# Will this change to a Trainium2 kernel pass its check?

The kernel runs 3 model parts in a row (dinov, qwen, clip) on the 8 cores of one Trainium2 chip. It is written with Tile and Bass and kept as a source tree under src/, which a build step joins into one file. The check builds it, runs it in the instruction-level simulator with the race detector on, and compares the outputs with a reference. The source before the change passes.

## The change

~~~diff
--- a/src/main.py
+++ b/src/main.py
@@ -8,7 +8,8 @@
 from src.dinov.kernel import run as run_dinov
 from src.dinov.plan import plan as plan_dinov
 from src.dinov.common import input_shard_spec as spec_dinov
-from src.qwen.kernel import tile_qwen25_bias_two_layers_t640_kernel as run_qwen
+from src.qwen.kernel import run as run_qwen
+from src.qwen.plan import plan as plan_qwen
 from src.qwen.kernel import input_shard_spec as spec_qwen
 from src.clip.main import tile_clip_text_quick_two_layers_t640_kernel as run_clip
 from src.clip.main import input_shard_spec as spec_clip
@@ -40,13 +41,13 @@
     return x
 def tile_stack_dinov_qwen_clip_kernel(tc, ins, outs):
     exchange = Exchange(tc)
-    for i, (name, run, spec, shape) in enumerate(LAYERS):
-        mine = {k[len(name) + 1 :]: v for k, v in ins.items() if k.startswith(name + "_")}
-        if i:
-            mine["x"] = hand_on(tc, name, outs[i - 1], shape, spec().get("x"))
-            run(tc, mine, [outs[i]])
-        else:
-            with contextlib.ExitStack() as stack:
-                arena = Arena(tc, stack, [consts.plan(), plan_dinov()])
-                run(tc, arena.layers[name], exchange, consts.Consts(tc.nc, arena.layers["shared"]), mine, outs[i])
+    mine = {name: {k[len(name) + 1 :]: v for k, v in ins.items() if k.startswith(name + "_")} for name, *_ in LAYERS}
+    with contextlib.ExitStack() as stack:
+        arena = Arena(tc, stack, [consts.plan(), plan_dinov(), plan_qwen()])
+        shared = consts.Consts(tc.nc, arena.layers["shared"])
+        run_dinov(tc, arena.layers["dinov"], exchange, shared, mine["dinov"], outs[0])
+        mine["qwen"]["x"] = hand_on(tc, "qwen", outs[0], LAYERS[1][3], None)
+        run_qwen(tc, arena.layers["qwen"], exchange, shared, mine["qwen"], outs[1])
+    mine["clip"]["x"] = hand_on(tc, "clip", outs[1], LAYERS[2][3], None)
+    run_clip(tc, mine["clip"], [outs[2]])
 
--- a/src/qwen/attn.py
+++ b/src/qwen/attn.py
@@ -1,6 +1,7 @@
 from types import SimpleNamespace
+from src.common.consts import EPS
 from src.qwen.common import (
-    ACTF, ALU, BF16, CHUNKS, CT, D, E, EPS, F32, HQ, KT, NEG, N_CORES, OT, P, PT, ROWS, RP, RT, SCALE, T,
+    ACTF, ALU, BF16, CHUNKS, CT, D, E, F32, HQ, KT, NEG, N_CORES, OT, P, PT, ROWS, RP, RT, SCALE, T,
 )
 from src.qwen.sched import Need
 from src.qwen.comm import gather_h2, kv_exchange, kv_slots
@@ -12,16 +13,16 @@
 HEAT_TURN, HEAT_MIX = 3, 2
 def rstd_by_table(cx, name, total, n):
     nc = cx.nc
-    r = cx.work.tile([total.shape[0], n], F32, name=name, tag="rstd", bufs=2)
+    r = cx.tile("rstd", [total.shape[0], n], F32, name)
     nc.scalar.activation(out=r[:], in_=total, func=ACTF.Ln, scale=1.0 / D, bias=cx.eps[:total.shape[0], 0:1])
     nc.scalar.activation(out=r[:], in_=r[:], func=ACTF.Exp, scale=-0.5)
     return r[:]
 def rstd_by_pow(cx, name, total):
     nc = cx.nc
-    r = cx.work.tile([OT, 2], F32, name=name, tag="rcol", bufs=2)
+    r = cx.tile("rcol", [OT, 2], F32, name)
     nc.vector.tensor_scalar(out=r[:, 0:1], in0=total, scalar1=1.0 / D, scalar2=EPS, op0=ALU.mult, op1=ALU.add)
     nc.gpsimd.tensor_tensor(out=r[:, 1:2], in0=r[:, 0:1], in1=cx.mhalf[:], op=ALU.pow)
-    dg = cx.work.tile([OT, OT], F32, name=name + "_d", tag="rdiag", bufs=2)
+    dg = cx.tile("rdiag", [OT, OT], F32, name + "_d")
     nc.vector.tensor_scalar_mul(dg[:], cx.ident32[:OT, :OT], r[:, 1:2])
     yield 0, 1500
     ps = cx.bank(name + "_b", F32, 1, 0)
@@ -31,8 +32,8 @@
 def first_norm(cx, ch):
     nc = cx.nc
     xin = cx.xin[ch]
-    sq = cx.wts.tile([PT, D], BF16, name=f"sq{ch}", tag=f"wd{2 + ch}")
-    r = cx.work.tile([PT, 4], F32, name=f"r0_{ch}", tag="r0", bufs=2)
+    sq = cx.tile(f"sq{ch}", [PT, D], BF16)
+    r = cx.tile("r0", [PT, 4], F32, f"r0_{ch}")
     nc.scalar.activation(out=sq[:], in_=xin[:], func=ACTF.Square, accum_out=r[:, 0:1])
     nc.scalar.activation(out=r[:, 1:2], in_=r[:, 0:1], func=ACTF.Ln, scale=1.0 / D, bias=cx.eps[:PT])
     nc.scalar.activation(out=r[:, 2:3], in_=r[:, 1:2], func=ACTF.Exp, scale=-0.5)
@@ -42,12 +43,12 @@
         mm = nc.tensor.transpose(xps[:, k * PT:(k + 1) * PT], xin[:, k:D:KT], cx.ident[:PT, :PT])
     passed(cx, ("x", 0, ch, 0), mm)
     view = xps[:, :KT * PT].rearrange("p (k t) -> p k t", t=PT)
-    h1 = cx.work.tile([P, KT, PT], BF16, name=f"h1_0_{ch}", tag="h1", bufs=2)
+    h1 = cx.tile("h1", [P, KT, PT], BF16, f"h1_0_{ch}")
     for ks in (slice(0, 6), slice(6, 12)):
         nc.vector.tensor_tensor(out=h1[:, ks], in0=view[:, ks], in1=cx.gpk[:, ks].unsqueeze(2).to_broadcast([P, 6, PT]), op=ALU.mult)
     yield 1000, 300
-    tables = cx.work.tile([P, 3, PT], F32, name=f"tab{ch}", tag="tab", bufs=2)
-    inv = cx.work.tile([P, PT], BF16, name=f"inv{ch}", tag="inv", bufs=2)
+    tables = cx.tile("tab", [P, 3, PT], F32, f"tab{ch}")
+    inv = cx.tile("inv", [P, PT], BF16, f"inv{ch}")
     def finish():
         ps = cx.bank(f"ps_r{ch}", F32, 0, 0)
         for i in (1, 0):
@@ -67,7 +68,7 @@
     yield 400, 0
 def rstd_of(cx, x, name, by_table):
     nc = cx.nc
-    sq = cx.work.tile([P, KT, OT], BF16, name=name + "_sq", tag="osend", bufs=2)
+    sq = cx.tile("osend", [P, KT, OT], BF16, name + "_sq")
     nc.scalar.activation(out=sq[:], in_=x[:], func=ACTF.Square)
     yield 0, 800
     ps = cx.bank(name + "_ps", F32, 0 if by_table else 1, 0)
@@ -84,7 +85,7 @@
 def scaled(cx, out, x, r, gain, ks):
     nc = cx.nc
     n = ks.stop - ks.start
-    t = cx.work.tile([P, KT, OT], F32, name="nrm", tag="nrm", bufs=1)
+    t = cx.tile("nrm", [P, KT, OT], F32)
     nc.vector.tensor_tensor(out=t[:, ks], in0=x[:, ks], in1=r.unsqueeze(1).to_broadcast([P, n, OT]), op=ALU.mult)
     nc.vector.tensor_tensor(out=out, in0=t[:, ks], in1=gain[:, ks].unsqueeze(2).to_broadcast([P, n, OT]), op=ALU.mult)
 def later_norm(cx, l, ch):
@@ -101,7 +102,7 @@
     half = E // 2
     shape = [half, heads, PT]
     cos, sin = tables[:, 0].unsqueeze(1), tables[:, 1].unsqueeze(1)
-    a, b = (cx.work.tile([P, heads, PT], F32, name=n, tag=f"{n}{heads}", bufs=1) for n in ("ropea", "ropeb"))
+    a, b = (cx.tile(f"{n}{heads}", [P, heads, PT], F32, n) for n in ("ropea", "ropeb"))
     nc.vector.tensor_tensor(out=b[:half], in0=src[half:], in1=sin[half:].to_broadcast(shape), op=ALU.mult)
     nc.vector.tensor_tensor(out=b[half:], in0=src[:half], in1=sin[:half].to_broadcast(shape), op=ALU.mult)
     nc.vector.tensor_tensor(out=a[:], in0=src, in1=cos.to_broadcast([P, heads, PT]), op=ALU.mult)
@@ -131,7 +132,7 @@
     cx.drv.post("kv", l, ch, wait=WAIT_KV if l else 5000)
 def queries(cx, l, ch):
     nc, w, h1 = cx.nc, cx.w[l], cx.h1[ch]
-    qT = cx.work.tile([P, HQ, PT], BF16, name=f"qT{l}_{ch}", tag="qT", bufs=2)
+    qT = cx.tile("qT", [P, HQ, PT], BF16, f"qT{l}_{ch}")
     cx.qT[ch] = qT[:].rearrange("p h t -> p (h t)")
     for part in range(2):
         ps = cx.bank(f"ps_q{l}_{ch}_{part}", F32, l, ch)
@@ -156,24 +157,24 @@
         self.keys = self.n * CT
         self.blocks = [(at, min(P, self.keys - at)) for at in range(0, self.keys, P)]
         self.full = sum(size == P for at, size in self.blocks)
-        self.pT = cx.work.tile([P, T // P, ROWS], BF16, name=f"pT{l}_{ch}", tag="pT", bufs=1)
+        self.pT = cx.tile("pT", [P, T // P, ROWS], BF16, f"pT{l}_{ch}")
         self.p, self.top, self.max_of, self.s = {}, {}, {}, None
     def score(self, r):
         cx, nc, l, ch, n = self.cx, self.cx.nc, self.l, self.ch, self.n
         if n > 1 or r % 2 == 0:
-            self.s = cx.score.tile([P, CHUNKS, 512], F32, name=f"ps_s{l}_{ch}_{r}", tag="s")
+            self.s = cx.psum("s", [P, CHUNKS, 512], F32, f"ps_s{l}_{ch}_{r}")
         s = self.s if n > 1 else self.s[:, r % 2:r % 2 + 1]
         for c in range(n):
             mm = nc.tensor.matmul(s[:RP, c, :CT], cx.qT[ch][:, r * RP:(r + 1) * RP], cx.kT[:, c * CT:(c + 1) * CT], start=True, stop=True)
         passed(cx, ("s", l, ch, r), mm)
         mask = cx.mask[:, 0:r + 2:r + 1, :] if n > 1 else cx.mask[:, 1 + r:2 + r, :]
-        sm = cx.work.tile([RP, CHUNKS, CT], F32, name=f"sm{l}_{ch}_{r}", tag="sm", bufs=2)
-        self.top[r] = top = cx.work.tile([RP, 4], F32, name=f"top{l}_{ch}_{r}", tag="top", bufs=4)
+        sm = cx.tile("sm", [RP, CHUNKS, CT], F32, f"sm{l}_{ch}_{r}")
+        self.top[r] = top = cx.tile("top", [RP, 4], F32, f"top{l}_{ch}_{r}")
         if n == 1 and r % 2:
             cx.tc.declare_no_dep(mm.ins, self.max_of[r - 1].ins.name, reason="the two score tiles are on banks of their own")
         self.max_of[r] = nc.vector.tensor_tensor_reduce(out=sm[:, :n], in0=s[:RP, :n, :CT], in1=mask, scale=-SCALE, scalar=-2 * NEG,
                                        op0=ALU.add, op1=ALU.min, accum_out=top[:, 0:1])
-        self.p[r] = p = cx.work.tile([RP, T], BF16, name=f"p{l}_{ch}_{r}", tag="p", bufs=2)
+        self.p[r] = p = cx.tile("p", [RP, T], BF16, f"p{l}_{ch}_{r}")
         nc.scalar.activation(out=p[:, :self.keys], in_=sm[:, :n].rearrange("p c t -> p (c t)"), func=ACTF.Exp,
                              bias=top[:, 0:1], scale=-1.0, accum_out=top[:, 1:2])
     def normalize(self, r):
@@ -224,14 +225,14 @@
     ps = cx.bank(f"ps_mix{l}_{ch}", F32, l, ch)
     for b, (at, size) in enumerate(blocks):
         nc.tensor.matmul(ps[:, :ROWS], cx.v[:size, b, :], sx.pT[:size, b, :], start=b == 0, stop=b == len(blocks) - 1)
-    mix = cx.work.tile([P, HQ, PT], BF16, name=f"mix{l}_{ch}", tag="mix", bufs=2)
+    mix = cx.tile("mix", [P, HQ, PT], BF16, f"mix{l}_{ch}")
     nc.scalar.copy(mix[:].rearrange("p h t -> p (h t)"), ps[:, :ROWS])
     cx.mix[ch] = mix
     heat(cx, HEAT_MIX)
     yield 246 * len(blocks), 700
 def project(cx, l, ch):
     nc, w, mix = cx.nc, cx.w[l], cx.mix[ch]
-    send = cx.work.tile([P, KT, OT], BF16, name=f"osend{l}_{ch}", tag="osend", bufs=2)
+    send = cx.tile("osend", [P, KT, OT], BF16, f"osend{l}_{ch}")
     recv = cx.orecv[ch]
     x = cx.x[ch]
     for i in range(2):
@@ -251,7 +252,7 @@
 def ffn_input(cx, l, ch, by_table=False):
     r = yield from rstd_of(cx, cx.x[ch], f"n2_{l}_{ch}", by_table)
     n = cx.split[ch]
-    h2 = cx.work.tile([P, n, KT // n, OT], BF16, name=f"h2_{l}_{ch}", tag="h2", bufs=2)
+    h2 = cx.tile("h2", [P, n, KT // n, OT], BF16, f"h2_{l}_{ch}")
     every = cx.h2in[ch]
     for i in range(n):
         scaled(cx, h2[:, i], cx.x[ch], r, g_m(cx, l), slice(i * KT // n, (i + 1) * KT // n))
@@ -259,11 +260,11 @@
     cx.h2[ch] = lambda k: every[:, k * n // KT, :, k % (KT // n), :]
 def landing(cx, l, ch, pair):
     n = cx.split[ch] = 3 if l == ch == 0 else 1
-    cx.orecv[ch] = cx.work.tile([P, KT, OT], BF16, name=f"orecv{l}_{ch}", tag="orecv", bufs=2)
-    cx.h2in[ch] = cx.big.tile([P, n, N_CORES, KT // n, OT], BF16, name=f"h2all{l}_{ch}", tag="h2all", bufs=2)
+    cx.orecv[ch] = cx.tile("orecv", [P, KT, OT], BF16, f"orecv{l}_{ch}")
+    cx.h2in[ch] = cx.tile("h2all", [P, n, N_CORES, KT // n, OT], BF16, f"h2all{l}_{ch}")
     outs = [*kv_slots(cx, ch), cx.orecv[ch][:], *(cx.h2in[ch][:, i] for i in range(n))]
     if pair:
-        cx.h1in[ch] = cx.work.tile([P, 2, KT, OT], BF16, name=f"h1_{l}_{ch}", tag="h1", bufs=2)
+        cx.h1in[ch] = cx.tile("h1", [P, 2, KT, OT], BF16, f"h1_{l}_{ch}")
         outs.append(cx.h1in[ch][:, 1])
     return outs, 2 + n + pair
 def chain(cx, l, ch):
--- a/src/qwen/common.py
+++ b/src/qwen/common.py
@@ -17,7 +17,6 @@
 F = 8960 // N_CORES
 FT = 9
 SCALE = 0.088388348
-EPS = 1e-6
 NEG = -1.0e37
 def fw(m):
     return min(P, F - m * P)
--- a/src/qwen/ffn.py
+++ b/src/qwen/ffn.py
@@ -12,7 +12,7 @@
     return lambda k: t[:, k, at:at + fw(m)]
 def gate_up(cx, l, ch):
     nc, w, h2 = cx.nc, cx.w[l], cx.h2[ch]
-    hid = cx.big.tile([P, FT, CT], BF16, name=f"hid{l}_{ch}", tag="hid", bufs=1)
+    hid = cx.tile("hid", [P, FT, CT], BF16, f"hid{l}_{ch}")
     parts = range(KT // QUANTUM)
     both = ("gate", "up")
     order = [(m, which, part) for m in range(FT) for which in both for part in parts]
@@ -22,14 +22,14 @@
     for m, which, part in order:
         n, cols = fw(m), tile_cols(w, which, m)
         if part == 0:
-            banks[m, which] = cx.ffn.tile([P, 512], F32, name=f"ps_{which}{l}_{ch}_{m}", tag="f")
+            banks[m, which] = cx.psum("f", [P, 512], F32, f"ps_{which}{l}_{ch}_{m}")
         ps = banks[m, which][:n, :CT]
         for k in range(part * QUANTUM, (part + 1) * QUANTUM):
             mm = nc.tensor.matmul(ps, cols(k), h2(k), start=k == 0, stop=k == KT - 1)
             if k == 0 and which == "gate":
                 passed(cx, ("g", l, ch, m), mm)
         if part == parts[-1] and which == "gate":
-            th = ths[m] = cx.work.tile([P, CT], F32, name="th", tag="th", bufs=2)
+            th = ths[m] = cx.tile("th", [P, CT], F32)
             nc.scalar.activation(out=th[:n], in_=ps, func=ACTF.Tanh, scale=0.5)
             nc.vector.tensor_scalar(out=th[:n], in0=th[:n], scalar1=0.5, scalar2=0.5, op0=ALU.mult, op1=ALU.add)
             nc.vector.tensor_tensor(out=th[:n], in0=th[:n], in1=ps, op=ALU.mult)
@@ -43,13 +43,13 @@
     yin = cx.yin[ch]
     take = add_piece if l + 1 < LAYERS else finish_piece
     for i, (lo, hi) in enumerate(PIECES):
-        send = cx.big.tile([P, N_CORES, hi - lo, OT], BF16, name=f"ysend{l}_{ch}_{lo}", tag="ysend", bufs=2)
+        send = cx.tile("ysend", [P, N_CORES, hi - lo, OT], BF16, f"ysend{l}_{ch}_{lo}")
         for m in range(lo, hi):
             if solo:
                 solo_down_tile(cx, l, ch, m, send, m - lo)
                 yield FT * 164, 0
                 continue
-            ps = cx.ffn.tile([P, 512], F32, name=f"ps_y{l}_{ch}_{m}", tag="f")
+            ps = cx.psum("f", [P, 512], F32, f"ps_y{l}_{ch}_{m}")
             for k in range(FT):
                 n = last if k == FT - 1 else P
                 mm = nc.tensor.matmul(ps[:, :CT], w.down[m // 3][:n, k, (m % 3) * P:(m % 3 + 1) * P], hid[:n, k, :],
@@ -63,7 +63,7 @@
         scatter_y(cx, yin[i], send[:])
         cx.drv.spawn(take(cx, l, ch, i, yin[i]), rank=0, wait=FIRST_WAIT if l == ch == 0 and hi == KT else 5200)
 def y_landing(cx, l, ch):
-    whole = cx.big.tile([P, N_CORES * KT * OT], BF16, name=f"yrecv{l}_{ch}", tag="yrecv", bufs=1)
+    whole = cx.tile("yrecv", [P, N_CORES * KT * OT], BF16, f"yrecv{l}_{ch}")
     cx.yin[ch] = []
     for lo, hi in PIECES:
         part = whole[:, N_CORES * lo * OT:N_CORES * hi * OT]
@@ -74,7 +74,7 @@
     lo, hi = PIECES[i]
     n = (hi - lo) * OT
     flat = recv.rearrange("p r m t -> p r (m t)")
-    s = cx.work.tile([P, 4, n], F32, name="ysum", tag="ysum", bufs=1)
+    s = cx.tile("ysum", [P, 4, n], F32)
     nc.vector.tensor_tensor(out=s[:], in0=flat[:, 0:4], in1=flat[:, 4:8], op=ALU.add)
     nc.vector.tensor_tensor(out=s[:, 0:2], in0=s[:, 0:2], in1=s[:, 2:4], op=ALU.add)
     nc.vector.tensor_tensor(out=s[:, 0], in0=s[:, 0], in1=s[:, 1], op=ALU.add)
@@ -85,17 +85,16 @@
     if PIECES[i][1] == KT:
         cx.drv.post("y", l, ch, wait=3200)
     yield 0, 0
-OUT_PARTS = ("wo0", "wo1", "wq00", "wq01")
 OUT_GROUPS = (((0, 1, 2, 3),), ((0,), (1,), (2, 3)))
 def out_landing(cx):
-    tiles = [cx.wts.tile([P, N_CORES, (hi - lo) * P], BF16, name=f"every{lo}", tag=tag) for tag, (lo, hi) in zip(OUT_PARTS, PIECES)]
+    tiles = [cx.tile(f"every{lo}", [P, N_CORES, (hi - lo) * P], BF16) for lo, hi in PIECES]
     cx.every = [[t[at:at + OT] for t in tiles] for at in (0, 64)]
     return [t[:, 1:] for half in cx.every for t in half], sum(len(g) for g in OUT_GROUPS)
 def finish_piece(cx, l, ch, i, recv):
     nc = cx.nc
     lo, hi = PIECES[i]
     group = next(g for g in OUT_GROUPS[ch] if i in g)
-    xb = cx.work.tile([P, hi - lo, OT], BF16, name=f"xb{ch}_{i}", tag="xb", bufs=4)
+    xb = cx.tile("xb", [P, hi - lo, OT], BF16, f"xb{ch}_{i}")
     sum_piece(cx, ch, i, recv, out=xb[:].rearrange("p m t -> p (m t)"))
     yield 0, 0 if ch and hi == KT else 2000
     yield Need("out link")
@@ -115,7 +114,7 @@
             if core.rank == 0:
                 for j in group:
                     cols = slice(PIECES[j][0] * P, PIECES[j][1] * P)
-                    out = cx.outs[0][ch * CT:(ch + 1) * CT, cols].rearrange("(r t) d -> t r d", t=OT)
+                    out = cx.out[ch * CT:(ch + 1) * CT, cols].rearrange("(r t) d -> t r d", t=OT)
                     nc.sync.dma_start(out=out, in_=cx.every[ch][j])
     if hi == KT:
         cx.drv.post("out", ch, wait=4000)
--- a/src/qwen/kernel.py
+++ b/src/qwen/kernel.py
@@ -1,10 +1,8 @@
 from types import SimpleNamespace
-import concourse.bass as bass
 from concourse import mybir
-from src.qwen.common import CHUNKS, ENG, F32, LAYERS, P
+from src.qwen.common import CHUNKS, ENG, F32, LAYERS, OT, P, PT
 from src.qwen.sched import Driver, Need
-from src.common.exchange import Exchange
-from src.qwen.setup import alloc, consts, identity, load_params, load_positions, load_rope, load_x, params, rope_tables
+from src.qwen.setup import alloc, zero_fills, load_params, load_positions, load_rope, load_x, params, rope_tables
 from src.qwen.prefetch import load_kv, plan
 from src.qwen.attn import chain, landing
 from src.qwen.ffn import down, gate_up, out_landing, y_landing
@@ -53,12 +51,12 @@
 def heat(cx, n, cols=512):
     if not cx.early or not n:
         return
-    junk = cx.ffn.tile([P, 512], F32, name=f"junk{cx.nc.next_id()}", tag="f")
+    junk = cx.psum("f", [P, 512], F32, f"junk{cx.nc.next_id()}")
     for _ in range(n):
         cx.nc.tensor.matmul(junk[:, :cols], cx.ones[:], cx.ones[:, 0:1].to_broadcast([P, cols]), start=True, stop=True)
 def bank(cx, name, dt, l, ch):
-    pool, tag = (cx.ffn, "f") if cx.early and l == ch == 0 else (cx.att, "m")
-    return pool.tile([P, 2048 // mybir.dt.size(dt)], dt, name=name, tag=tag)
+    slot = "f" if cx.early and l == ch == 0 else "m"
+    return cx.psum(slot, [P, 2048 // mybir.dt.size(dt)], dt, name)
 def after_setup(cx):
     rope_tables(cx)
     yield 200, 0
@@ -70,11 +68,13 @@
     yield Need(*event)
     yield from gen
 ARRIVALS = {("wkv", 0): 6000, ("wkv", 1): 12300, ("wq", 0): 11300, ("wq", 1): 13800, ("wq", 2): 16000, ("wq", 3): 18500}
-def context(tc, ins, outs):
-    cx = SimpleNamespace(tc=tc, nc=tc.nc, ins=ins, outs=outs)
+def context(tc, tiles, exchange, consts, ins, out):
+    cx = SimpleNamespace(tc=tc, nc=tc.nc, ins=ins, out=out, tile=tiles.tile, psum=tiles.bank)
+    cx.ident, cx.ones, cx.ones32, cx.eps = consts.ident, consts.ones, consts.ones_f, consts.eps
+    cx.ident32, cx.mhalf = consts.ident_f[0:PT, 0:PT], consts.minus_half[0:OT]
     cx.early = True
     cx.drv = Driver(idle=lambda now, until: warm(cx, now, until))
-    cx.exchange = Exchange(tc)
+    cx.exchange = exchange
     cx.plan, cx.loads, cx.lanes = plan(), [], []
     cx.sets = []
     cx.w = [SimpleNamespace(q={}, gate=[], up=[], down=[]) for _ in range(LAYERS)]
@@ -82,28 +82,18 @@
         setattr(cx, name, {})
     cx.bank = lambda *args: bank(cx, *args)
     return cx
-def tile_qwen25_bias_two_layers_t640_kernel(tc, ins, outs):
+def run(tc, tiles, exchange, consts, ins, out):
     nc = tc.nc
-    cx = context(tc, ins, outs)
-    with (
-        tc.tile_pool(name="keep", bufs=1) as cx.keep,
-        tc.tile_pool(name="wts", bufs=1) as cx.wts,
-        tc.tile_pool(name="work", bufs=1) as cx.work,
-        tc.tile_pool(name="big", bufs=1) as cx.big,
-        tc.tile_pool(name="ffn", bufs=4, space=bass.MemoryType.PSUM) as cx.ffn,
-        tc.psum_pool(name="score", bufs=1) as cx.score,
-        tc.psum_pool(name="att", bufs=2) as cx.att,
-        tc.manual_schedule(engines={ENG.PE, ENG.Activation, ENG.DVE, ENG.Pool}),
-    ):
+    cx = context(tc, tiles, exchange, consts, ins, out)
+    with tc.manual_schedule(engines={ENG.PE, ENG.Activation, ENG.DVE, ENG.Pool}):
         alloc(cx)
         load_x(cx, 0)
         load_kv(cx, 0)
         load_rope(cx)
         nc.scalar.preload_act_table_set("natural_log_exp_and_others")
-        identity(cx)
         load_params(cx)
         load_positions(cx)
-        consts(cx)
+        zero_fills(cx)
         relink(cx, *(landing(cx, 0, ch, pair=False) for ch in range(CHUNKS)))
         cx.drv.expect(ARRIVALS)
         cx.drv.spawn(after_setup(cx), rank=0, wait=6400)
--- /dev/null
+++ b/src/qwen/plan.py
@@ -0,0 +1,33 @@
+from src.common.arena import Plan
+def plan():
+    p = Plan("qwen")
+    at = p.row(
+        "kept", "down:passes", mask=3200, kT=1280, vT=1280, v=1280, prm=192, gpk=32, rope=640, pos=64, prows=256
+    )
+    at = p.row(at, "down:last", x0=1920, x1=1920)
+    p.row(
+        at, "chains:passes", rstd=(160, 2), r0=(32, 2), inv=(160, 2), top=(32, 4), rcol=(32, 2), rdiag=(160, 2),
+        ropea1=320, ropeb1=320,
+    )
+    at = p.row("early", "chains:last", xb=(320, 4))
+    p.row(at, "chains:passes", sm=(2560, 2), pT=4800, ropea3=960)
+    at = p.row("queue", "down:passes", wk=3072, wv=3072, wq10=4608, wq11=4608)
+    p.row(at, "last:start", every8=4096)
+    p.row(at + 4608, "last:start", every10=4096)
+    at = p.row(at, "down:passes", wq00=4608, wq01=4608)
+    p.row(at, "down:last", wgate0=6144, wup0=6144)
+    at = p.row("late", "chains:last", hid=5760, h2all=(7680, 2), yrecv=7680, ysend=(2560, 2), ysum=2560)
+    p.row(at, "chains:passes", h2=(960, 2))
+    at = p.row("wide", "chains:passes", h1=(1920, 2), tab=(960, 2), qT=(960, 2), nrm=1920)
+    p.row(at, "last:start", every0=8192)
+    p.row(at + 9216, "last:start", every4=8192)
+    at = p.row(at, "down:passes", wo0=9216, wo1=9216)
+    for i, slots in enumerate((dict(xin0=3072), dict(xin1=3072), dict(sq0=3072, cs=1024), dict(sq1=3072, brow=2048))):
+        p.row(at + 6912 * i, "down:chains", **slots)
+    at = p.row(at, "passes:last", wd0=6912, wd1=6912, wd2=6912, wd3=6912)
+    p.row(at, "chains:last", wgate1=6144, wup1=6144, wgate4=2304, wup4=2304)
+    at = p.row("right", "chains:last", wgate2=6144, wup2=6144, wgate3=6144, wup3=6144, th=(1280, 2))
+    p.row(at, "chains:passes", orecv=(960, 2), ropeb3=960, p=(1280, 2), mix=(960, 2), osend=(960, 2))
+    p.banks(0, "chains:last", f=(1, 4), s=2, m=(1, 2))
+    return p
+
--- a/src/qwen/prefetch.py
+++ b/src/qwen/prefetch.py
@@ -23,14 +23,14 @@
     cx.loads.append(section)
 def load_kv(cx, l, anchor=None):
     w = cx.w[l]
-    w.kv = [cx.wts.tile([P, KT, E], BF16, name=f"w{i}{l}", tag=f"w{i}") for i in "kv"]
+    w.kv = [cx.tile(f"w{i}", [P, KT, E], BF16, f"w{i}{l}") for i in "kv"]
     for i, t in zip("kv", w.kv):
         load(cx, t, [(t[:], by_row(cx, f"w_{i}", l))], anchor, window=4 if l else None)
 def load_q(cx, l, parts, anchor=None):
     w = cx.w[l]
     for part in parts:
         for half in range(2):
-            t = cx.wts.tile([P, KT // 2, 3 * E], BF16, name=f"wq{l}_{part}{half}", tag=f"wq{part}{half}")
+            t = cx.tile(f"wq{part}{half}", [P, KT // 2, 3 * E], BF16, f"wq{l}_{part}{half}")
             src = by_row(cx, "w_q", l)[:, half * 6:half * 6 + 6, part * 3 * E:(part + 1) * 3 * E]
             load(cx, t, [(t[:, k:k + 3], src[:, k:k + 3]) for k in (0, 3)], anchor, window=4 if l else None)
             w.q[part, half] = t
@@ -38,7 +38,7 @@
     w = cx.w[l]
     w.o = []
     for i in range(2):
-        t = cx.wts.tile([P, HQ, D // 2], BF16, name=f"wo{l}_{i}", tag=f"wo{i}")
+        t = cx.tile(f"wo{i}", [P, HQ, D // 2], BF16, f"wo{l}_{i}")
         src = by_row(cx, "w_o", l)[:, :, i * D // 2:(i + 1) * D // 2]
         load(cx, t, [(t[:, h:h + 2], src[:, h:h + 2]) for h in range(0, HQ, 2)], anchor, window=4 if l else None)
         w.o.append(t)
@@ -46,7 +46,7 @@
     w = cx.w[l]
     cols = slice(2 * i * P, min(F, (2 * i + 2) * P))
     for name in ("gate", "up"):
-        t = cx.wts.tile([P, KT, cols.stop - cols.start], BF16, name=f"w{name}{l}_{i}", tag=f"w{name}{i}")
+        t = cx.tile(f"w{name}{i}", [P, KT, cols.stop - cols.start], BF16, f"w{name}{l}_{i}")
         src = by_row(cx, f"w_{name}", l)[:, :, cols]
         load(cx, t, [(t[:, k:k + 6], src[:, k:k + 6]) for k in (0, 6)], anchor, window=None if l == i == 0 else 4)
         getattr(w, name).append(t)
@@ -54,7 +54,7 @@
     w, src = cx.w[l], cx.ins["w_down"][l]
     full = (FT - 1) * P
     cols = slice(i * 3 * P, (i + 1) * 3 * P)
-    t = cx.wts.tile([P, FT, 3 * P], BF16, name=f"wd{l}_{i}", tag=f"wd{i}")
+    t = cx.tile(f"wd{i}", [P, FT, 3 * P], BF16, f"wd{l}_{i}")
     rows = src[:full, cols].rearrange("(k p) n -> p k n", p=P)
     load(cx, t, [(t[:, k:k + 4, :], rows[:, k:k + 4]) for k in (0, 4)] + [(t[:F - full, FT - 1, :], src[full:, cols])], anchor)
     w.down.append(t)
--- a/src/qwen/setup.py
+++ b/src/qwen/setup.py
@@ -1,8 +1,7 @@
 import numpy as np
-from concourse.masks import make_identity
 from src.common.topology import arms
 from src.qwen.common import (
-    ALU, BF16, CHUNKS, CT, D, E, ENG, EPS, F32, HQ, KT, LAYERS, NEG, N_CORES, OT, P, PT, RP, RT, SYNC, T,
+    ALU, BF16, CHUNKS, CT, D, E, ENG, F32, HQ, KT, LAYERS, NEG, N_CORES, OT, P, PT, RP, RT, SYNC, T,
 )
 def position_table():
     table = np.zeros((N_CORES, RP, RT + N_CORES), np.float32)
@@ -15,29 +14,22 @@
             table[c, :, RT + b] = OT * (c ^ b)
     return table
 def alloc(cx):
-    pool = cx.keep
-    cx.ident = pool.tile([P, P], BF16, name="ident")
-    cx.ones = pool.tile([P, P], BF16, name="ones")
-    cx.ident32 = pool.tile([PT, PT], F32, name="ident32")
-    cx.ones32 = pool.tile([PT, P], F32, name="ones32")
-    cx.mhalf = pool.tile([OT, 1], F32, name="mhalf")
-    cx.eps = pool.tile([P, 1], F32, name="eps")
-    cx.prm = pool.tile([P, 2 * LAYERS * KT], F32, name="prm")
-    cx.gpk = pool.tile([P, KT], BF16, name="gpk")
-    cx.brow = cx.big.tile([P, (HQ + 2) * E], BF16, name="brow", tag="hid", bufs=1)
-    cx.rope = pool.tile([P, CHUNKS, 2, PT], BF16, name="rope")
-    cx.mask = pool.tile([RP, 1 + RT, CT], BF16, name="mask")
-    cx.kT = pool.tile([P, T], BF16, name="kT")
-    cx.vT = pool.tile([P, T], BF16, name="vT")
-    cx.v = pool.tile([P, T // P, E], BF16, name="v")
-    cx.cs = pool.tile([PT, CHUNKS, 4, E // 2], BF16, name="cs")
-    cx.pos = pool.tile([RP, RT + N_CORES], F32, name="pos")
-    cx.rows = pool.tile([P, P], BF16, name="prows")
-    cx.x = [pool.tile([P, KT, OT], F32, name=f"x{ch}") for ch in range(CHUNKS)]
+    cx.prm = cx.tile("prm", [P, 2 * LAYERS * KT], F32)
+    cx.gpk = cx.tile("gpk", [P, KT], BF16)
+    cx.brow = cx.tile("brow", [P, (HQ + 2) * E], BF16)
+    cx.rope = cx.tile("rope", [P, CHUNKS, 2, PT], BF16)
+    cx.mask = cx.tile("mask", [RP, 1 + RT, CT], BF16)
+    cx.kT = cx.tile("kT", [P, T], BF16)
+    cx.vT = cx.tile("vT", [P, T], BF16)
+    cx.v = cx.tile("v", [P, T // P, E], BF16)
+    cx.cs = cx.tile("cs", [PT, CHUNKS, 4, E // 2], BF16)
+    cx.pos = cx.tile("pos", [RP, RT + N_CORES], F32)
+    cx.rows = cx.tile("prows", [P, P], BF16)
+    cx.x = [cx.tile(f"x{ch}", [P, KT, OT], F32) for ch in range(CHUNKS)]
 def load_x(cx, ch, anchor=None):
     nc, tc = cx.nc, cx.tc
     rows = cx.ins["x"].rearrange("(h t) d -> t h d", h=CHUNKS)
-    cx.xin[ch] = cx.wts.tile([PT, D], BF16, name=f"xin{ch}", tag=f"wd{ch}")
+    cx.xin[ch] = cx.tile(f"xin{ch}", [PT, D], BF16)
     for core in arms(tc, ENG.SP):
         for here, there in sides(core):
             inst = nc.sync.dma_start(out=cx.xin[ch][here, :], in_=rows[there, ch, :])
@@ -76,20 +68,12 @@
     return cx.prm[:, l * KT:(l + 1) * KT]
 def g_m(cx, l):
     return cx.prm[:, (LAYERS + l) * KT:(LAYERS + l + 1) * KT]
-def identity(cx):
+def zero_fills(cx):
     nc = cx.nc
-    make_identity(nc, cx.ident[:])
     nc.vector.memset(cx.brow[:], 0.0)
-    nc.vector.memset(cx.ones[:], 1.0)
     nc.vector.memset(cx.rows[64:, :], 0.0)
-def consts(cx):
-    nc = cx.nc
-    nc.vector.memset(cx.eps[:], EPS)
-    nc.vector.memset(cx.ones32[:], 1.0)
-    nc.vector.memset(cx.mhalf[:], -0.5)
     nc.vector.memset(cx.mask[:, 0, :], 0.0)
     nc.vector.memset(cx.v[:], 0.0)
-    nc.vector.tensor_copy(cx.ident32[:], cx.ident[:PT, :PT])
 def params(cx):
     nc = cx.nc
     ps = cx.bank("ps_prm", BF16, 0, 1)
@@ -110,7 +94,7 @@
     nc.vector.tensor_scalar_mul(cx.rope[half:, :, 1], view[half:, :, 1], -1.0)
 def masks(cx):
     nc = cx.nc
-    both = cx.work.tile([RP, 2, N_CORES, OT], F32, name="steps", tag="sm", bufs=2)
+    both = cx.tile("sm", [RP, 2, N_CORES, OT], F32, "steps")
     step, keys = both[:, 0], both[:, 1]
     nc.gpsimd.iota(step, pattern=[[0, N_CORES], [1, OT]], base=0, channel_multiplier=0, allow_small_or_imprecise_dtypes=True)
     nc.vector.tensor_tensor(out=keys, in0=step, in1=cx.pos[:, RT:].unsqueeze(2).to_broadcast([RP, N_CORES, OT]), op=ALU.add)
--- a/src/qwen/solo.py
+++ b/src/qwen/solo.py
@@ -9,11 +9,11 @@
 def solo_gate_up(cx, l, ch):
     nc, w = cx.nc, cx.w[l]
     h2, gathered = cx.h2[ch], cx.h2in[ch]
-    hid = cx.hid[ch] = cx.big.tile([P, FT, CT], BF16, name=f"hid{l}_{ch}", tag="hid", bufs=1)
+    hid = cx.hid[ch] = cx.tile("hid", [P, FT, CT], BF16, f"hid{l}_{ch}")
     for m in range(FT):
         n = fw(m)
-        th = cx.work.tile([P, CT], F32, name="th", tag="th", bufs=2)
-        banks = [cx.ffn.tile([P, 512], F32, name=f"ps_{which}{l}_{ch}_{m}", tag="f") for which in ("gate", "up")]
+        th = cx.tile("th", [P, CT], F32)
+        banks = [cx.psum("f", [P, 512], F32, f"ps_{which}{l}_{ch}_{m}") for which in ("gate", "up")]
         gate, up = (bank[:n, :CT] for bank in banks)
         summed, bent, out = semaphores(cx)
         reads = [w.gate[m // 2], w.up[m // 2], gathered]
@@ -38,7 +38,7 @@
     last = F - (FT - 1) * P
     cols = slice(m % 3 * P, (m % 3 + 1) * P)
     summed, _, out = semaphores(cx)
-    ps = cx.ffn.tile([P, 512], F32, name=f"ps_y{l}_{ch}_{m}", tag="f")
+    ps = cx.psum("f", [P, 512], F32, f"ps_y{l}_{ch}_{m}")
     with cx.tc.tile_critical(name=f"down{l}_{ch}_{m}", done={(summed, 1): [hid, w], (out, 1): [ps, send]}):
         for k in range(FT):
             n = last if k == FT - 1 else P
~~~

## Review

The change moves the qwen layer from tile pools to a shared Arena with a Plan of rows. How does Arena place rows, order phases and hand out tiles and banks?

~~~text
$ cat -n src/common/arena.py | sed -n '1,71p'
1	import math
2	from concourse import mybir
3	from src.common.names import P
4	STAGES = (
5	    "ln1", "attend", "oproj", "gates", "down",
6	    "chains", "passes", "last",
7	    "start", "rest",
8	)
9	BANK_BYTES = 2048
10	SIZES = {
11	    "shared": 1600,
12	    "kept": 12544,
13	    "small": 1376,
14	    "early": 12288,
15	    "queue": 36864,
16	    "late": 38656,
17	    "wide": 72640,
18	    "right": 36864,
19	}
20	AREAS, END = {}, 0
21	for _name, _size in SIZES.items():
22	    AREAS[_name] = END
23	    END += _size
24	class Slot:
25	    def __init__(self, start, size, bufs, life):
26	        first, _, last = life.partition(":")
27	        self.start, self.size, self.bufs, self.end = start, size, bufs, start + size * bufs
28	        self.first, self.last = STAGES.index(first), STAGES.index(last or first)
29	    def meets(self, other):
30	        bytes_meet = self.start < other.end and other.start < self.end
31	        return bytes_meet and self.first <= other.last and other.first <= self.last
32	class Plan:
33	    def __init__(self, layer):
34	        self.layer, self.sbuf, self.psum = layer, {}, {}
35	    def row(self, at, life, **slots):
36	        return self._row(self.sbuf, AREAS.get(at, at), life, slots)
37	    def banks(self, at, life, **slots):
38	        return self._row(self.psum, at, life, slots)
39	    def _row(self, space, at, life, slots):
40	        for name, size in slots.items():
41	            assert name not in space, f"{self.layer}: slot {name} is planned twice"
42	            size, bufs = size if isinstance(size, tuple) else (size, 1)
43	            space[name] = Slot(at, size, bufs, life)
44	            at = space[name].end
45	        return at
46	def check(plans, space, end):
47	    slots = [(f"{p.layer}.{name}", s) for p in plans for name, s in getattr(p, space).items()]
48	    for i, (name, s) in enumerate(slots):
49	        assert s.end <= end, f"{space}: {name} ends at {s.end}, behind {end}"
50	        for other, o in slots[:i]:
51	            assert not s.meets(o), f"{space}: {name} ({s.start}-{s.end}) and {other} ({o.start}-{o.end}) meet"
52	class Tiles:
53	    def __init__(self, arena, plan):
54	        self.arena, self.plan = arena, plan
55	    def _tile(self, pool, space, unit, slot, shape, dtype, name):
56	        s = space[slot]
57	        size = math.prod(shape[1:]) * mybir.dt.size(dtype)
58	        assert shape[0] <= P and size <= s.size * unit, f"{self.plan.layer}.{slot}: {shape} needs {size} bytes"
59	        tag = f"{self.plan.layer}_{slot}"
60	        return pool.tile(shape, dtype, name=name or tag, tag=tag, bufs=s.bufs, offset=s.start * unit)
61	    def tile(self, slot, shape, dtype, name=None):
62	        return self._tile(self.arena.sbuf, self.plan.sbuf, 1, slot, shape, dtype, name)
63	    def bank(self, slot, shape, dtype, name=None):
64	        return self._tile(self.arena.psum, self.plan.psum, BANK_BYTES, slot, shape, dtype, name)
65	class Arena:
66	    def __init__(self, tc, stack, plans):
67	        check(plans, "sbuf", END)
68	        check(plans, "psum", 8)
69	        self.sbuf = stack.enter_context(tc.sbuf_pool(name="sbuf", bufs=1, reuse_waits="tile"))
70	        self.psum = stack.enter_context(tc.psum_pool(name="psum", bufs=1, reuse_waits="tile"))
71	        self.layers = {p.layer: Tiles(self, p) for p in plans}
~~~

The Arena places each slot at a fixed offset and checks life spans by stage names. Which shared constants exist, with which shapes, values and writing engines?

~~~text
$ cat -n src/common/consts.py | sed -n '1,30p'
1	from src.common.arena import Plan
2	from src.common.names import ALU, BF16, F32, P
3	EPS = 1e-6
4	def plan():
5	    p = Plan("shared")
6	    p.row("shared", "ln1:rest", ident=256, ident_f=512, ones=256, ones_f=512, eps=32, minus_half=32)
7	    return p
8	class Consts:
9	    def __init__(self, nc, tiles):
10	        self.nc = nc
11	        self.ident, self.ones = (tiles.tile(n, [P, P], BF16) for n in ("ident", "ones"))
12	        self.ident_f, self.ones_f = (tiles.tile(n, [P, P], F32) for n in ("ident_f", "ones_f"))
13	        self.eps, self.minus_half = (tiles.tile(n, [P, 1], F32) for n in ("eps", "minus_half"))
14	    def make(self):
15	        nc = self.nc
16	        nc.gpsimd.memset(self.ident_f[:], 0.0)
17	        nc.gpsimd.affine_select(
18	            out=self.ident_f[:],
19	            in_=self.ident_f[:],
20	            compare_op=ALU.not_equal,
21	            fill=1.0,
22	            base=0,
23	            pattern=[[-1, P]],
24	            channel_multiplier=1,
25	        )
26	        nc.gpsimd.tensor_copy(self.ident[:], self.ident_f[:])
27	        nc.vector.memset(self.eps[:], EPS)
28	        nc.vector.memset(self.ones[:], 1.0)
29	        nc.vector.memset(self.ones_f[:], 1.0)
30	        nc.vector.memset(self.minus_half[:], -0.5)
~~~

Consts.make fills the shared tiles. Which rows, phases and banks does the dinov plan declare?

~~~text
$ cat -n src/dinov/plan.py | sed -n '1,40p'
1	from src.common.arena import Plan
2	def plan():
3	    p = Plan("dinov")
4	    at = p.row("kept", "ln1:gates", x2=6912, gotA=2304, gotB=2304)
5	    p.row(at, "ln1:attend", zeros=1024)
6	    p.row(
7	        "small", "ln1:down", bias_qkv=32, ga=64, ba=32, head_rows=32, safe=32, scale=32, top=32, judge_tmp=128,
8	        any_unsafe=32, vec_rows=256, ffn_rows=256, vec=384, bo_ls=64,
9	    )
10	    p.row("early", "ln1:down", w0=12288)
11	    p.row("queue", "ln1:gates", w1=12288, w2=12288, w3=12288)
12	    p.row("right", "ln1:oproj", woA=24576, woB=12288)
13	    p.row("right", "gates:down", w8=12288, w9=12288, w10=12288)
14	    at = p.row(
15	        "late", "ln1:attend", h=27648, w_qkv=13824, q01=2304, k01=2304, qk2=2304, kq2=2304, v=3584, mix=3456,
16	        mixA=2304, mixB=2304, inv=96, own_x=6144, ls_row=3072, mix_exact=3456,
17	    )
18	    p.row(
19	        at, "ln1", xt0=3072, xt1=3072, xt2=3072, xt3=3072, xt4=3072, ln1_row=6144, bias_row=1152,
20	        sq_q01=2304, sq_k01=2304, sq_qk2=2304, stats=(96, 2), mv=(32, 2), rstd=(32, 2), xn=(3072, 2),
21	    )
22	    at = p.row(at, "attend", exp0=2048, exp1=2048, exp2=2048, exp3=2048, exp4=2048, exp5=2048)
23	    p.row(
24	        at, "attend", x_q=6912, x_k=6912, x_joined=3072, x_top=32, x_shift=32, x_prob=2304, x_total=32,
25	        x_probT=2304, x_inv=32, x_unsafe=32,
26	    )
27	    p.row(
28	        "late", "oproj:down", hid=9216, hid_got=9216, x2h=6912, rows0=1024, rows1=1024, rows2=1024, rows3=1024,
29	        rows4=512, rows5=512, every0=4096, every1=2048, every2=2048,
30	    )
31	    p.row(
32	        "wide", "oproj:gates", h2all=6912, w4=12288, w5=12288, w6=12288, w7=12288, xb=1728, c=3456,
33	        rstd2=288, act=(1152, 3),
34	    )
35	    p.row("wide", "down", y=(288, 3))
36	    p.banks(0, "ln1", turned0=1, turned1=1, pq01=(1, 2), pk01=(1, 2), pqk2=(1, 2))
37	    p.banks(0, "attend", score0=2, score1=2, acc=3, side=1)
38	    p.banks(0, "oproj:gates", b0=1, b1=1, b2=1, b3=1, b4=1, b5=1, b6=1, b7=1)
39	    p.banks(0, "down", down=(1, 5), turned=(1, 2))
40	    return p
~~~

dinov's slots end at stage down at the latest. In which order do qwen's loads, zero fills and relink come, and what ends the kernel?

~~~text
$ cat -n src/qwen/kernel.py | sed -n '80,114p'
80	    cx.w = [SimpleNamespace(q={}, gate=[], up=[], down=[]) for _ in range(LAYERS)]
81	    for name in ("xin", "h1", "qT", "mix", "h2", "hid", "h1in", "h2in", "orecv", "yin", "split"):
82	        setattr(cx, name, {})
83	    cx.bank = lambda *args: bank(cx, *args)
84	    return cx
85	def tile_qwen25_bias_two_layers_t640_kernel(tc, ins, outs):
86	    nc = tc.nc
87	    cx = context(tc, ins, outs)
88	    with (
89	        tc.tile_pool(name="keep", bufs=1) as cx.keep,
90	        tc.tile_pool(name="wts", bufs=1) as cx.wts,
91	        tc.tile_pool(name="work", bufs=1) as cx.work,
92	        tc.tile_pool(name="big", bufs=1) as cx.big,
93	        tc.tile_pool(name="ffn", bufs=4, space=bass.MemoryType.PSUM) as cx.ffn,
94	        tc.psum_pool(name="score", bufs=1) as cx.score,
95	        tc.psum_pool(name="att", bufs=2) as cx.att,
96	        tc.manual_schedule(engines={ENG.PE, ENG.Activation, ENG.DVE, ENG.Pool}),
97	    ):
98	        alloc(cx)
99	        load_x(cx, 0)
100	        load_kv(cx, 0)
101	        load_rope(cx)
102	        nc.scalar.preload_act_table_set("natural_log_exp_and_others")
103	        identity(cx)
104	        load_params(cx)
105	        load_positions(cx)
106	        consts(cx)
107	        relink(cx, *(landing(cx, 0, ch, pair=False) for ch in range(CHUNKS)))
108	        cx.drv.expect(ARRIVALS)
109	        cx.drv.spawn(after_setup(cx), rank=0, wait=6400)
110	        for ch in range(CHUNKS):
111	            cx.drv.spawn(chain(cx, 0, ch), rank=1 + ch, wait=(3200, 9000)[ch])
112	        cx.drv.spawn(main(cx), rank=9)
113	        cx.drv.run()
114	        cx.exchange.close()
~~~

kernel.py line 107 opens the exchange before the driver runs and line 114 closes it. The change removes identity and consts from qwen setup and renames slots there. How do setup's loads, zero fills and table builders order their writes and reads?

~~~text
$ cat -n src/qwen/setup.py | sed -n '30,109p'
30	    cx.kT = pool.tile([P, T], BF16, name="kT")
31	    cx.vT = pool.tile([P, T], BF16, name="vT")
32	    cx.v = pool.tile([P, T // P, E], BF16, name="v")
33	    cx.cs = pool.tile([PT, CHUNKS, 4, E // 2], BF16, name="cs")
34	    cx.pos = pool.tile([RP, RT + N_CORES], F32, name="pos")
35	    cx.rows = pool.tile([P, P], BF16, name="prows")
36	    cx.x = [pool.tile([P, KT, OT], F32, name=f"x{ch}") for ch in range(CHUNKS)]
37	def load_x(cx, ch, anchor=None):
38	    nc, tc = cx.nc, cx.tc
39	    rows = cx.ins["x"].rearrange("(h t) d -> t h d", h=CHUNKS)
40	    cx.xin[ch] = cx.wts.tile([PT, D], BF16, name=f"xin{ch}", tag=f"wd{ch}")
41	    for core in arms(tc, ENG.SP):
42	        for here, there in sides(core):
43	            inst = nc.sync.dma_start(out=cx.xin[ch][here, :], in_=rows[there, ch, :])
44	            if anchor is not None:
45	                tc.add_manual_dep(inst.ins, anchor.ins.name, SYNC, reason="behind the first chunk's loads")
46	def sides(core):
47	    c = core.rank
48	    return [(slice(i * OT, (i + 1) * OT), slice(who * OT, (who + 1) * OT)) for i, who in enumerate((c, c ^ 1))]
49	def load_rope(cx):
50	    nc, tc = cx.nc, cx.tc
51	    nc.scalar.dma_start(out=cx.gpk[:], in_=cx.ins["g_a"][0].rearrange("(p k) -> p k", k=KT))
52	    cos, sin = (cx.ins[name].rearrange("(h t) d -> t h d", h=CHUNKS) for name in ("cos", "sin"))
53	    for core in arms(tc, ENG.Activation):
54	        for here, there in sides(core):
55	            nc.scalar.dma_start(out=cx.cs[here, :, 0, :], in_=cos[there, :, :])
56	            nc.scalar.dma_start(out=cx.cs[here, :, 2, :], in_=sin[there, :, :])
57	def load_positions(cx):
58	    nc, tc = cx.nc, cx.tc
59	    pos = nc.inline_tensor(position_table(), name="positions")
60	    for core in arms(tc, ENG.Pool):
61	        nc.gpsimd.dma_start(out=cx.pos[:], in_=pos[core.rank])
62	B_Q = 2 * LAYERS * KT
63	B_K = B_Q + LAYERS * HQ
64	B_V = B_K + LAYERS
65	def load_params(cx):
66	    nc = cx.nc
67	    at = 0
68	    for name in ("b_k", "b_v", "b_q"):
69	        row = cx.ins[name][0:1, :]
70	        nc.gpsimd.dma_start(out=cx.brow[0:1, at:at + row.shape[1]], in_=row)
71	        at += row.shape[1]
72	    for name, at in (("b_k", B_K), ("b_v", B_V), ("b_q", B_Q), ("g_m", LAYERS * KT), ("g_a", 0)):
73	        src = cx.ins[name].rearrange("l (k p) -> (l k) p", p=P)
74	        nc.gpsimd.dma_start(out=cx.rows[at:at + src.shape[0], :], in_=src)
75	def g_a(cx, l):
76	    return cx.prm[:, l * KT:(l + 1) * KT]
77	def g_m(cx, l):
78	    return cx.prm[:, (LAYERS + l) * KT:(LAYERS + l + 1) * KT]
79	def identity(cx):
80	    nc = cx.nc
81	    make_identity(nc, cx.ident[:])
82	    nc.vector.memset(cx.brow[:], 0.0)
83	    nc.vector.memset(cx.ones[:], 1.0)
84	    nc.vector.memset(cx.rows[64:, :], 0.0)
85	def consts(cx):
86	    nc = cx.nc
87	    nc.vector.memset(cx.eps[:], EPS)
88	    nc.vector.memset(cx.ones32[:], 1.0)
89	    nc.vector.memset(cx.mhalf[:], -0.5)
90	    nc.vector.memset(cx.mask[:, 0, :], 0.0)
91	    nc.vector.memset(cx.v[:], 0.0)
92	    nc.vector.tensor_copy(cx.ident32[:], cx.ident[:PT, :PT])
93	def params(cx):
94	    nc = cx.nc
95	    ps = cx.bank("ps_prm", BF16, 0, 1)
96	    nc.tensor.transpose(ps[:, :B_Q], cx.rows[:B_Q, :], cx.ident[:B_Q, :B_Q])
97	    nc.vector.tensor_copy(cx.prm[:], ps[:, :B_Q])
98	def rope_tables(cx):
99	    nc = cx.nc
100	    half = E // 2
101	    both = cx.cs[:].rearrange("p c (i j) e -> p c i j e", i=2)
102	    nc.vector.tensor_copy(both[:, :, :, 1], both[:, :, :, 0])
103	    ps = cx.bank("ps_rope", BF16, 0, 1)
104	    view = ps[:, :2 * CHUNKS * PT].rearrange("p (c i t) -> p c i t", c=CHUNKS, i=2)
105	    for ch in range(CHUNKS):
106	        for i in range(2):
107	            nc.tensor.transpose(view[:, ch, i], cx.cs[:, ch, 2 * i:2 * i + 2, :].rearrange("p a e -> p (a e)"), cx.ident[:PT, :PT])
108	    nc.vector.tensor_copy(cx.rope[:, :, 0], view[:, :, 0])
109	    nc.vector.tensor_copy(cx.rope[:half, :, 1], view[:half, :, 1])
~~~

Setup lines 66-71 load the biases into brow by gpsimd DMA; identity at line 82 cleared brow before load_params in kernel.py, while the changed run calls zero_fills after load_params. Which lines read brow, rows, ones32, mhalf and ident32?

~~~text
$ grep -rnE 'brow|cx\.rows|ones32|mhalf|ident32|cx\.eps|cx\.ones' src/qwen
src/qwen/setup.py:20:    cx.ones = pool.tile([P, P], BF16, name="ones")
src/qwen/setup.py:21:    cx.ident32 = pool.tile([PT, PT], F32, name="ident32")
src/qwen/setup.py:22:    cx.ones32 = pool.tile([PT, P], F32, name="ones32")
src/qwen/setup.py:23:    cx.mhalf = pool.tile([OT, 1], F32, name="mhalf")
src/qwen/setup.py:24:    cx.eps = pool.tile([P, 1], F32, name="eps")
src/qwen/setup.py:27:    cx.brow = cx.big.tile([P, (HQ + 2) * E], BF16, name="brow", tag="hid", bufs=1)
src/qwen/setup.py:35:    cx.rows = pool.tile([P, P], BF16, name="prows")
src/qwen/setup.py:70:        nc.gpsimd.dma_start(out=cx.brow[0:1, at:at + row.shape[1]], in_=row)
src/qwen/setup.py:74:        nc.gpsimd.dma_start(out=cx.rows[at:at + src.shape[0], :], in_=src)
src/qwen/setup.py:82:    nc.vector.memset(cx.brow[:], 0.0)
src/qwen/setup.py:83:    nc.vector.memset(cx.ones[:], 1.0)
src/qwen/setup.py:84:    nc.vector.memset(cx.rows[64:, :], 0.0)
src/qwen/setup.py:87:    nc.vector.memset(cx.eps[:], EPS)
src/qwen/setup.py:88:    nc.vector.memset(cx.ones32[:], 1.0)
src/qwen/setup.py:89:    nc.vector.memset(cx.mhalf[:], -0.5)
src/qwen/setup.py:92:    nc.vector.tensor_copy(cx.ident32[:], cx.ident[:PT, :PT])
src/qwen/setup.py:96:    nc.tensor.transpose(ps[:, :B_Q], cx.rows[:B_Q, :], cx.ident[:B_Q, :B_Q])
src/qwen/attn.py:16:    nc.scalar.activation(out=r[:], in_=total, func=ACTF.Ln, scale=1.0 / D, bias=cx.eps[:total.shape[0], 0:1])
src/qwen/attn.py:23:    nc.gpsimd.tensor_tensor(out=r[:, 1:2], in0=r[:, 0:1], in1=cx.mhalf[:], op=ALU.pow)
src/qwen/attn.py:25:    nc.vector.tensor_scalar_mul(dg[:], cx.ident32[:OT, :OT], r[:, 1:2])
src/qwen/attn.py:28:    nc.tensor.matmul(ps[:, :OT], cx.ones32[:OT], dg[:], start=True, stop=True)
src/qwen/attn.py:37:    nc.scalar.activation(out=r[:, 1:2], in_=r[:, 0:1], func=ACTF.Ln, scale=1.0 / D, bias=cx.eps[:PT])
src/qwen/attn.py:54:            nc.tensor.matmul(ps[:, i * PT:(i + 1) * PT], r[:, 2 + i:3 + i].to_broadcast([PT, P]), cx.ident32[:], start=True, stop=True)
src/qwen/attn.py:59:    bias = {name: (cx.brow[:, i * E:(i + 1) * E], inv[:]) for i, name in enumerate(order)}
src/qwen/attn.py:76:            nc.tensor.matmul(ps[:, :OT], cx.ones[:], sq[:, k, :], start=k == 0, stop=k == KT - 1)
src/qwen/attn.py:81:        nc.tensor.matmul(ps[:OT, 0:1], sq[:, k, :], cx.ones[:, 0:1], start=k == 0, stop=k == KT - 1)
src/qwen/attn.py:96:    whole = lambda i: (cx.rows[:], cx.ident[:, i:i + 1].to_broadcast([P, PT]))
src/qwen/kernel.py:58:        cx.nc.tensor.matmul(junk[:, :cols], cx.ones[:], cx.ones[:, 0:1].to_broadcast([P, cols]), start=True, stop=True)
~~~

attn.py line 59 takes the layer-0 biases from brow as matmul operands beside inv, and line 96 takes whole rows for later layers. Does the reference give the qwen biases values other than zero?

~~~text
$ grep -rnE 'b_q|b_k|b_v|tol|allclose|normal|seed' reference.py
11:    return (shift + scale * jax.random.normal(key, shape, jnp.float32)).astype(jnp.bfloat16)
19:    return {'dinov_x': _draw(ks[0], (1152, 1536), 1.0, 0.0), 'dinov_g_a': _draw(ks[1], (1536,), 0.1, 1.0), 'dinov_b_a': _draw(ks[2], (1536,), 0.1, 0.0), 'dinov_w_q': _draw(ks[3], (1536, 1536), 0.03317, 0.0), 'dinov_b_q': _draw(ks[4], (1536,), 0.1, 0.0), 'dinov_w_k': _draw(ks[5], (1536, 1536), 0.03317, 0.0), 'dinov_b
33:def _dinov(x, g_a, b_a, w_q, b_q, w_k, b_k, w_v, b_v, w_o, b_o, ls_a, g_m, b_m, w_gate, b_gate, w_up, b_up, w_down, b_down, ls_m):
34:    x, g_a, b_a, w_q, b_q, w_k, b_k, w_v, b_v, w_o, b_o, ls_a, g_m, b_m, w_gate, b_gate, w_up, b_up, w_down, b_down, ls_m = (a.astype(jnp.float32) for a in (x, g_a, b_a, w_q, b_q, w_k, b_k, w_v, b_v, w_o, b_o, ls_a, g_m, b_m, w_gate, b_gate, w_up, b_up, w_down, b_down, ls_m))
36:    q = (h @ w_q + b_q).reshape(1152, 24, 1, 64)
37:    k = (h @ w_k + b_k).reshape(1152, 24, 64)
38:    val = (h @ w_v + b_v).reshape(1152, 24, 64)
51:def _qwen(x, g_a, w_q, b_q, w_k, b_k, w_v, b_v, w_o, g_m, w_gate, w_up, w_down, cos, sin):
52:    x, g_a, w_q, b_q, w_k, b_k, w_v, b_v, w_o, g_m, w_gate, w_up, w_down, cos, sin = (a.astype(jnp.float32) for a in (x, g_a, w_q, b_q, w_k, b_k, w_v, b_v, w_o, g_m, w_gate, w_up, w_down, cos, sin))
55:        q = (h @ w_q[i] + b_q[i]).reshape(640, 2, 6, 128)
56:        k = (h @ w_k[i] + b_k[i]).reshape(640, 2, 128)
57:        val = (h @ w_v[i] + b_v[i]).reshape(640, 2, 128)
72:def _clip(x, g_a, b_a, w_q, b_q, w_k, b_k, w_v, b_v, w_o, b_o, g_m, b_m, w_up, b_up, w_down, b_down):
73:    x, g_a, b_a, w_q, b_q, w_k, b_k, w_v, b_v, w_o, b_o, g_m, b_m, w_up, b_up, w_down, b_down = (a.astype(jnp.float32) for a in (x, g_a, b_a, w_q, b_q, w_k, b_k, w_v, b_v, w_o, b_o, g_m, b_m, w_up, b_up, w_down, b_down))
76:        q = (h @ w_q[i] + b_q[i]).reshape(640, 20, 1, 64)
77:        k = (h @ w_k[i] + b_k[i]).reshape(640, 20, 64)
78:        val = (h @ w_v[i] + b_v[i]).reshape(640, 20, 64)
92:def reference(dinov_x, dinov_g_a, dinov_b_a, dinov_w_q, dinov_b_q, dinov_w_k, dinov_b_k, dinov_w_v, dinov_b_v, dinov_w_o, dinov_b_o, dinov_ls_a, dinov_g_m, dinov_b_m, dinov_w_gate, dinov_b_gate, dinov_w_up, dinov_b_up, dinov_w_down, dinov_b_down, dinov_ls_m, qwen_g_a, qwen_w_q, qwen_b_q, qwen_w_k, qwen_b_k, qwen_w_v
93:    y0 = _dinov(dinov_x, dinov_g_a, dinov_b_a, dinov_w_q, dinov_b_q, dinov_w_k, dinov_b_k, dinov_w_v, dinov_b_v, dinov_w_o, dinov_b_o, dinov_ls_a, dinov_g_m, dinov_b_m, dinov_w_gate, dinov_b_gate, dinov_w_up, dinov_b_up, dinov_w_down, dinov_b_down, dinov_ls_m)
94:    y1 = _qwen(y0[:640, :1536], qwen_g_a, qwen_w_q, qwen_b_q, qwen_w_k, qwen_b_k, qwen_w_v, qwen_b_v, qwen_w_o, qwen_g_m, qwen_w_gate, qwen_w_up, qwen_w_down, qwen_cos, qwen_sin)
95:    y2 = _clip(y1[:640, :1280], clip_g_a, clip_b_a, clip_w_q, clip_b_q, clip_w_k, clip_b_k, clip_w_v, clip_b_v, clip_w_o, clip_b_o, clip_g_m, clip_b_m, clip_w_up, clip_b_up, clip_w_down, clip_b_down)
~~~

reference.py lines 55-57 add b_q, b_k and b_v in qwen, and attn.py line 59 pairs slices of brow with inv as bias operands. Do attn.py lines 31-110 use brow for the first layer's key, value and query biases and for nothing later?

~~~text
$ cat -n src/qwen/attn.py | sed -n '31,110p'
31	def first_norm(cx, ch):
32	    nc = cx.nc
33	    xin = cx.xin[ch]
34	    sq = cx.wts.tile([PT, D], BF16, name=f"sq{ch}", tag=f"wd{2 + ch}")
35	    r = cx.work.tile([PT, 4], F32, name=f"r0_{ch}", tag="r0", bufs=2)
36	    nc.scalar.activation(out=sq[:], in_=xin[:], func=ACTF.Square, accum_out=r[:, 0:1])
37	    nc.scalar.activation(out=r[:, 1:2], in_=r[:, 0:1], func=ACTF.Ln, scale=1.0 / D, bias=cx.eps[:PT])
38	    nc.scalar.activation(out=r[:, 2:3], in_=r[:, 1:2], func=ACTF.Exp, scale=-0.5)
39	    nc.scalar.activation(out=r[:, 3:4], in_=r[:, 1:2], func=ACTF.Exp, scale=0.5)
40	    xps = cx.bank(f"ps_x{ch}", BF16, 0, 0)
41	    for k in range(KT):
42	        mm = nc.tensor.transpose(xps[:, k * PT:(k + 1) * PT], xin[:, k:D:KT], cx.ident[:PT, :PT])
43	    passed(cx, ("x", 0, ch, 0), mm)
44	    view = xps[:, :KT * PT].rearrange("p (k t) -> p k t", t=PT)
45	    h1 = cx.work.tile([P, KT, PT], BF16, name=f"h1_0_{ch}", tag="h1", bufs=2)
46	    for ks in (slice(0, 6), slice(6, 12)):
47	        nc.vector.tensor_tensor(out=h1[:, ks], in0=view[:, ks], in1=cx.gpk[:, ks].unsqueeze(2).to_broadcast([P, 6, PT]), op=ALU.mult)
48	    yield 1000, 300
49	    tables = cx.work.tile([P, 3, PT], F32, name=f"tab{ch}", tag="tab", bufs=2)
50	    inv = cx.work.tile([P, PT], BF16, name=f"inv{ch}", tag="inv", bufs=2)
51	    def finish():
52	        ps = cx.bank(f"ps_r{ch}", F32, 0, 0)
53	        for i in (1, 0):
54	            nc.tensor.matmul(ps[:, i * PT:(i + 1) * PT], r[:, 2 + i:3 + i].to_broadcast([PT, P]), cx.ident32[:], start=True, stop=True)
55	        nc.scalar.copy(inv[:], ps[:, PT:2 * PT])
56	        nc.scalar.copy(tables[:, 2], ps[:, :PT])
57	        nc.vector.tensor_tensor(out=tables[:, :2], in0=cx.rope[:, ch], in1=ps[:, :PT].unsqueeze(1).to_broadcast([P, 2, PT]), op=ALU.mult)
58	    order = ["k", "v"] + [f"q{h}" for h in range(HQ)]
59	    bias = {name: (cx.brow[:, i * E:(i + 1) * E], inv[:]) for i, name in enumerate(order)}
60	    cx.h1[ch] = SimpleNamespace(at=lambda k: h1[:, k, :], rstd=tables[:, 2], tables=tables, bias=bias, finish=finish)
61	def residual(cx, ch):
62	    nc = cx.nc
63	    ps = cx.bank(f"ps_res{ch}", BF16, 0, 0)
64	    for k in range(KT):
65	        nc.tensor.transpose(ps[:, k * OT:(k + 1) * OT], cx.xin[ch][:OT, k * P:(k + 1) * P], cx.ident[:OT, :OT])
66	    nc.scalar.copy(cx.x[ch][:].rearrange("p k t -> p (k t)"), ps[:, :KT * OT])
67	    yield 400, 0
68	def rstd_of(cx, x, name, by_table):
69	    nc = cx.nc
70	    sq = cx.work.tile([P, KT, OT], BF16, name=name + "_sq", tag="osend", bufs=2)
71	    nc.scalar.activation(out=sq[:], in_=x[:], func=ACTF.Square)
72	    yield 0, 800
73	    ps = cx.bank(name + "_ps", F32, 0 if by_table else 1, 0)
74	    if by_table:
75	        for k in range(KT):
76	            nc.tensor.matmul(ps[:, :OT], cx.ones[:], sq[:, k, :], start=k == 0, stop=k == KT - 1)
77	        r = rstd_by_table(cx, name, ps[:, :OT], OT)
78	        yield 400, 700
79	        return r
80	    for k in range(KT):
81	        nc.tensor.matmul(ps[:OT, 0:1], sq[:, k, :], cx.ones[:, 0:1], start=k == 0, stop=k == KT - 1)
82	    yield 400, 300
83	    return (yield from rstd_by_pow(cx, name, ps[:OT, 0:1]))
84	def scaled(cx, out, x, r, gain, ks):
85	    nc = cx.nc
86	    n = ks.stop - ks.start
87	    t = cx.work.tile([P, KT, OT], F32, name="nrm", tag="nrm", bufs=1)
88	    nc.vector.tensor_tensor(out=t[:, ks], in0=x[:, ks], in1=r.unsqueeze(1).to_broadcast([P, n, OT]), op=ALU.mult)
89	    nc.vector.tensor_tensor(out=out, in0=t[:, ks], in1=gain[:, ks].unsqueeze(2).to_broadcast([P, n, OT]), op=ALU.mult)
90	def later_norm(cx, l, ch):
91	    h1 = cx.h1in[ch]
92	    r = yield from rstd_of(cx, cx.x[ch], f"n1_{l}_{ch}", by_table=False)
93	    scaled(cx, h1[:, 0], cx.x[ch], r, g_a(cx, l), slice(0, KT))
94	    cx.exchange.swap((h1[:, 1], h1[:, 0]))
95	    yield 0, WAIT_H1
96	    whole = lambda i: (cx.rows[:], cx.ident[:, i:i + 1].to_broadcast([P, PT]))
97	    cx.h1[ch] = SimpleNamespace(at=lambda k: h1[:, :, k, :], rstd=None, finish=None, tables=cx.rope[:, ch],
98	                                bias={**{f"q{h}": whole(B_Q + l * HQ + h) for h in range(HQ)}, "k": whole(B_K + l), "v": whole(B_V + l)})
99	def rope_into(cx, out, src, tables, heads):
100	    nc = cx.nc
101	    half = E // 2
102	    shape = [half, heads, PT]
103	    cos, sin = tables[:, 0].unsqueeze(1), tables[:, 1].unsqueeze(1)
104	    a, b = (cx.work.tile([P, heads, PT], F32, name=n, tag=f"{n}{heads}", bufs=1) for n in ("ropea", "ropeb"))
105	    nc.vector.tensor_tensor(out=b[:half], in0=src[half:], in1=sin[half:].to_broadcast(shape), op=ALU.mult)
106	    nc.vector.tensor_tensor(out=b[half:], in0=src[:half], in1=sin[:half].to_broadcast(shape), op=ALU.mult)
107	    nc.vector.tensor_tensor(out=a[:], in0=src, in1=cos.to_broadcast([P, heads, PT]), op=ALU.mult)
108	    nc.vector.tensor_tensor(out=out, in0=a[:], in1=b[:], op=ALU.add)
109	def keys_values(cx, l, ch):
110	    nc, w, h1 = cx.nc, cx.w[l], cx.h1[ch]
~~~

The change shares one Exchange between dinov and qwen where qwen built its own. Does the rest of dinov's kernel close the exchange?

~~~text
$ cat -n src/dinov/kernel.py | sed -n '80,102p'
80	            i = 2 * (f % 4)
81	            accs = [k.bank(f"b{b}", [P, 512], F32) for b in (i, i + 1)]
82	            gate_up_tile(k, f, [0, 1, 2, 3], accs)
83	            if f % FPC == FPC - 1:
84	                send_hidden(k, f + 1 - FPC, f + 1)
85	            if f == FT - 2:
86	                make_residual(k)
87	            if f == SPLIT:
88	                load_down(k, 3)
89	                send_residual(k)
90	    with tc.manual_schedule(engines={ENG.PE}):
91	        mlp_down(k)
92	def run(tc, tiles, exchange, consts, ins, out):
93	    k = Kernel(tc, tiles, consts, ins, out)
94	    k.exchange = exchange
95	    k.x2 = k.tile("x2", [P, KT, TL], F32)
96	    k.gotA = k.tile("gotA", [P, R, TL], BF16)
97	    k.gotB = k.tile("gotB", [P, R, TL], BF16)
98	    k.w_slots = [f"w{i}" for i in (*range(11), 0)]
99	    k.nc.scalar.preload_act_table_set("natural_log_exp_and_others")
100	    got_all = attention_stages(k)
101	    mlp_stages(k, got_all)
102	    k.exchange.close()
~~~

Lines 90-98 of attn.py use whole rows from prows for later layers, while the first layer reads brow. Which matmul adds the bias in keys_values and queries?

~~~text
$ cat -n src/qwen/attn.py | sed -n '109,150p'
109	def keys_values(cx, l, ch):
110	    nc, w, h1 = cx.nc, cx.w[l], cx.h1[ch]
111	    ps = [cx.bank(f"ps_{what}{l}_{ch}", F32, l, ch)[:, :PT] for what in "kv"]
112	    own = slice(ch * CT, ch * CT + PT)
113	    if h1.finish:
114	        yield Need("wkv", ch)
115	    for i in range(2):
116	        for k in range(KT):
117	            nc.tensor.matmul(ps[i], w.kv[i][:, k, :], h1.at(k), start=k == 0, stop=False)
118	        if h1.finish and i == 0:
119	            yield 500, 0
120	            yield Need("rope")
121	            h1.finish()
122	    for i, what in enumerate("kv"):
123	        nc.tensor.matmul(ps[i], *h1.bias[what], start=False, stop=True)
124	    rope_into(cx, cx.kT[:, own].unsqueeze(1), ps[0].unsqueeze(1), h1.tables, 1)
125	    if h1.rstd is None:
126	        nc.scalar.copy(cx.vT[:, own], ps[1])
127	    else:
128	        nc.vector.tensor_tensor(out=cx.vT[:, own], in0=ps[1], in1=h1.rstd, op=ALU.mult)
129	    kv_exchange(cx, ch)
130	    yield 1100, 0
131	    cx.drv.post("kv", l, ch, wait=WAIT_KV if l else 5000)
132	def queries(cx, l, ch):
133	    nc, w, h1 = cx.nc, cx.w[l], cx.h1[ch]
134	    qT = cx.work.tile([P, HQ, PT], BF16, name=f"qT{l}_{ch}", tag="qT", bufs=2)
135	    cx.qT[ch] = qT[:].rearrange("p h t -> p (h t)")
136	    for part in range(2):
137	        ps = cx.bank(f"ps_q{l}_{ch}_{part}", F32, l, ch)
138	        for half in range(2):
139	            if l == ch == 0:
140	                yield Need("wq", 2 * part + half)
141	            for k in range(half * 6, half * 6 + 6):
142	                for i in range(3):
143	                    mm = nc.tensor.matmul(ps[:, i * PT:(i + 1) * PT], w.q[part, half][:, k % 6, i * E:(i + 1) * E], h1.at(k),
144	                                          start=k == i == 0, stop=False, skip_group_check=True)
145	                    if k % 6 == i == 0:
146	                        passed(cx, ("q", l, ch, 2 * part + half), mm)
147	            yield 740, 0
148	        for i in range(3):
149	            nc.tensor.matmul(ps[:, i * PT:(i + 1) * PT], *h1.bias[f"q{part * 3 + i}"], start=False, stop=True, skip_group_check=True)
150	        rope_into(cx, qT[:, part * 3:part * 3 + 3], ps[:, :3 * PT].rearrange("p (h t) -> p h t", t=PT), h1.tables, 3)
~~~

The bias operand brow is multiplied in attn.py lines 123 and 149. Where in src/ are Consts.make, ident_f and minus_half called or used, so that the shared tiles are written before qwen reads them?

~~~text
$ grep -rnE '\.make\(|ident_f|ones_f|minus_half' src
src/common/consts.py:6:    p.row("shared", "ln1:rest", ident=256, ident_f=512, ones=256, ones_f=512, eps=32, minus_half=32)
src/common/consts.py:12:        self.ident_f, self.ones_f = (tiles.tile(n, [P, P], F32) for n in ("ident_f", "ones_f"))
src/common/consts.py:13:        self.eps, self.minus_half = (tiles.tile(n, [P, 1], F32) for n in ("eps", "minus_half"))
src/common/consts.py:16:        nc.gpsimd.memset(self.ident_f[:], 0.0)
src/common/consts.py:18:            out=self.ident_f[:],
src/common/consts.py:19:            in_=self.ident_f[:],
src/common/consts.py:26:        nc.gpsimd.tensor_copy(self.ident[:], self.ident_f[:])
src/common/consts.py:29:        nc.vector.memset(self.ones_f[:], 1.0)
src/common/consts.py:30:        nc.vector.memset(self.minus_half[:], -0.5)
src/dinov/common.py:43:        self.ident, self.ident_f, self.ones, self.ones_f, self.eps = c.ident, c.ident_f, c.ones, c.ones_f, c.eps
src/dinov/params.py:8:    k.consts.make()
src/dinov/guard.py:37:        self.k.nc.tensor.transpose(self.bank[0:6, 0:P], self.k.top[:], self.k.ident_f[:])
src/dinov/guard.py:42:        nc.vector.tensor_scalar_mul(spread, k.ident_f[0:6, 0:6], high)
src/dinov/guard.py:45:        k.nc.tensor.matmul(self.bank[:, 256:262], k.ones_f[0:6, :], k.judge_tmp[0:6, 8:14], start=True, stop=True)
~~~

dinov/params.py line 8 calls make. Line 19 of reference.py was cut before the qwen entries; dinov's biases there have scale 0.1. Do the qwen biases have scale 0.1 or more?

~~~text
$ grep -rnE ''"'"'qwen_b_q'"'"': _draw\(ks\[[0-9]+\], \([0-9, ]+\), (0\.[1-9]|[1-9]).*'"'"'qwen_b_k'"'"': _draw\(ks\[[0-9]+\], \([0-9, ]+\), (0\.[1-9]|[1-9]).*'"'"'qwen_b_v'"'"': _draw\(ks\[[0-9]+\], \([0-9, ]+\), (0\.[1-9]|[1-9])' reference.py
19:    return {'dinov_x': _draw(ks[0], (1152, 1536), 1.0, 0.0), 'dinov_g_a': _draw(ks[1], (1536,), 0.1, 1.0), 'dinov_b_a': _draw(ks[2], (1536,), 0.1, 0.0), 'dinov_w_q': _draw(ks[3], (1536, 1536), 0.03317, 0.0), 'dinov_b_q': _draw(ks[4], (1536,), 0.1, 0.0), 'dinov_w_k': _draw(ks[5], (1536, 1536), 0.03317, 0.0), 'dinov_b
~~~

The bias scales matched 0.1 or more, and the tolerance values were not shown. The zeroed brow decides the judgement: does the check report a value mismatch?

## Verdict

1. The change moves qwen's tiles to fixed Arena offsets, shares Exchange and Consts with dinov, and puts zero_fills in place of qwen's identity and consts, with the fills of brow, rows, mask and v that they held.
2. Before: kernel.py lines 103-104 call identity, whose setup.py line 82 clears brow, and then load_params, whose line 70 loads b_k, b_v and b_q into row 0 of brow.
3. Now: run calls load_params, load_positions and then zero_fills, so the DVE memset of the whole of brow follows the DMAs. Tile likely orders the memset behind them, so no race opens, and the biases become zero.
4. Readers: attn.py line 59 takes brow, and lines 123 and 149 add it in layer 0. reference.py lines 55-57 add the biases, with scales of at least 0.1 by the match on line 19. Row 0 is lost, so qwen's output and clip's input change. Tolerance values were not read.
5. The memset of rows[64:] is harmless to the bias rows if they end by row 64; line 96 reads them for layer 1.
6. Shared constants: dinov/params.py line 8 calls make, and EPS is 1e-6.
7. Exchange: dinov/kernel.py line 102 closes it before qwen opens it.
8. Overlaps: arena.py check refuses slots that meet; dinov's slots end at stage down.
9. Open: the collectives between open pools were not read. They weigh less than step 3.

Forecast: wrong values.

## The check

~~~text
tile_stack_dinov_qwen_clip.py: 36 modules, 3423 lines
Relative error of output 0 in the simulator: 2.994e-03
Relative error of output 1 in the simulator: 2.257e-01
Relative error of output 2 in the simulator: 2.659e-01
E   AssertionError: relative error 2.256700e-01 > 2e-2 in output 1
E   assert 0.22566995064384426 < 0.02
1 failed
~~~

## Finding the cause

The check reports relative error 2.256700e-01 in output 1 against 2e-2, while output 0 stands at 2.994e-03. In the changed kernel.py, does zero_fills stand after load_params, and with which exact lines?

~~~text
$ cat -n src/qwen/kernel.py | sed -n '84,104p'
84	    return cx
85	def run(tc, tiles, exchange, consts, ins, out):
86	    nc = tc.nc
87	    cx = context(tc, tiles, exchange, consts, ins, out)
88	    with tc.manual_schedule(engines={ENG.PE, ENG.Activation, ENG.DVE, ENG.Pool}):
89	        alloc(cx)
90	        load_x(cx, 0)
91	        load_kv(cx, 0)
92	        load_rope(cx)
93	        nc.scalar.preload_act_table_set("natural_log_exp_and_others")
94	        load_params(cx)
95	        load_positions(cx)
96	        zero_fills(cx)
97	        relink(cx, *(landing(cx, 0, ch, pair=False) for ch in range(CHUNKS)))
98	        cx.drv.expect(ARRIVALS)
99	        cx.drv.spawn(after_setup(cx), rank=0, wait=6400)
100	        for ch in range(CHUNKS):
101	            cx.drv.spawn(chain(cx, 0, ch), rank=1 + ch, wait=(3200, 9000)[ch])
102	        cx.drv.spawn(main(cx), rank=9)
103	        cx.drv.run()
104	        cx.exchange.close()
~~~

Whether moving the fills is safe depends on what load_params and zero_fills each write in the changed setup.py. Do the two meet on other tiles than brow?

~~~text
$ cat -n src/qwen/setup.py | sed -n '48,82p'
48	            nc.scalar.dma_start(out=cx.cs[here, :, 2, :], in_=sin[there, :, :])
49	def load_positions(cx):
50	    nc, tc = cx.nc, cx.tc
51	    pos = nc.inline_tensor(position_table(), name="positions")
52	    for core in arms(tc, ENG.Pool):
53	        nc.gpsimd.dma_start(out=cx.pos[:], in_=pos[core.rank])
54	B_Q = 2 * LAYERS * KT
55	B_K = B_Q + LAYERS * HQ
56	B_V = B_K + LAYERS
57	def load_params(cx):
58	    nc = cx.nc
59	    at = 0
60	    for name in ("b_k", "b_v", "b_q"):
61	        row = cx.ins[name][0:1, :]
62	        nc.gpsimd.dma_start(out=cx.brow[0:1, at:at + row.shape[1]], in_=row)
63	        at += row.shape[1]
64	    for name, at in (("b_k", B_K), ("b_v", B_V), ("b_q", B_Q), ("g_m", LAYERS * KT), ("g_a", 0)):
65	        src = cx.ins[name].rearrange("l (k p) -> (l k) p", p=P)
66	        nc.gpsimd.dma_start(out=cx.rows[at:at + src.shape[0], :], in_=src)
67	def g_a(cx, l):
68	    return cx.prm[:, l * KT:(l + 1) * KT]
69	def g_m(cx, l):
70	    return cx.prm[:, (LAYERS + l) * KT:(LAYERS + l + 1) * KT]
71	def zero_fills(cx):
72	    nc = cx.nc
73	    nc.vector.memset(cx.brow[:], 0.0)
74	    nc.vector.memset(cx.rows[64:, :], 0.0)
75	    nc.vector.memset(cx.mask[:, 0, :], 0.0)
76	    nc.vector.memset(cx.v[:], 0.0)
77	def params(cx):
78	    nc = cx.nc
79	    ps = cx.bank("ps_prm", BF16, 0, 1)
80	    nc.tensor.transpose(ps[:, :B_Q], cx.rows[:B_Q, :], cx.ident[:B_Q, :B_Q])
81	    nc.vector.tensor_copy(cx.prm[:], ps[:, :B_Q])
82	def rope_tables(cx):
~~~

Kernel.py lines 94-96 stand with zero_fills after load_params, and setup.py lines 62 and 73 both write brow; line 74 also clears rows from 64. Does clearing before loading bring output 1 under 2e-2?

The message names output 1, the qwen result, with relative error 2.256700e-01 against 2e-2; output 0 is at 2.994e-03, so dinov is sound, and output 2 follows from output 1. In src/qwen/kernel.py line 94 load_params writes b_k, b_v and b_q of layer 0 into row 0 of brow by gpsimd DMA (setup.py line 62), and line 96 then calls zero_fills, whose line 73 clears the whole of brow on the vector engine. The biases become zero before the matmuls that take them as operands through attn.py's bias table. The change set this off by replacing identity, which cleared brow before load_params, with zero_fills placed where consts had stood, after it.

~~~diff
--- a/src/qwen/kernel.py
+++ b/src/qwen/kernel.py
@@ -91,9 +91,9 @@
         load_kv(cx, 0)
         load_rope(cx)
         nc.scalar.preload_act_table_set("natural_log_exp_and_others")
+        zero_fills(cx)
         load_params(cx)
         load_positions(cx)
-        zero_fills(cx)
         relink(cx, *(landing(cx, 0, ch, pair=False) for ch in range(CHUNKS)))
         cx.drv.expect(ARRIVALS)
         cx.drv.spawn(after_setup(cx), rank=0, wait=6400)
~~~

The layer-0 biases stay in brow, because the DMAs now follow the memset. Output 1 should likely fall to a relative error of a few 1e-3 and output 2 below 2e-2, and the check should pass. An ordering fault elsewhere in the new placement remains possible, though less likely.

~~~text
tile_stack_dinov_qwen_clip.py: 36 modules, 3423 lines
Relative error of output 0 in the simulator: 2.994e-03
Relative error of output 1 in the simulator: 5.937e-03
Relative error of output 2 in the simulator: 6.083e-03
1 passed
~~~

The fix was run again with one part left out at a time (lines of the changed kernel):
- src/qwen/kernel.py:94: needed; without it: E   concourse.bass_interp.WorkerFailure: Worker process crashed during simulation: 1 (exit code 1), 2 (exit code 1), 3 (exit code 1), 4 (exit code 1), 5 (exit code 1), 6 (exit code 1), 7 (exit code 1)
- src/qwen/kernel.py:96: needed; without it: E   AssertionError: relative error 2.256700e-01 > 2e-2 in output 1

## Why

In the changed src/qwen/kernel.py, load_params puts the layer-0 biases into row 0 of the tile brow by gpsimd DMA, and zero_fills, called after it, clears the whole of brow with a vector memset. The layer-0 bias matmuls in src/qwen/attn.py then take zeros, and output 1 failed with relative error 2.256700e-01. With zero_fills moved before load_params the error fell to 5.937e-03 and the check passed; with the late call kept beside the early one, 2.256700e-01 came back. All four fills of zero_fills move together in these runs, so that brow is the one that matters comes from the source lines.

In these runs the check passed where brow was cleared before load_params and not again after it, as with identity before the change, and output 1 failed where zero_fills cleared brow after load_params.

Read before the verdict: src/common/arena.py:1-71, src/common/consts.py:1-30, src/dinov/plan.py:1-40, src/qwen/kernel.py:80-114, src/qwen/setup.py:30-109, src/qwen/attn.py:31-110, src/dinov/kernel.py:80-102, src/qwen/attn.py:109-150.
